# Will this change to a Trainium2 kernel pass its check?

The kernel runs 3 model parts in a row (siglip, confl, internlm) on the 8 cores of one Trainium2 chip. It is written with Tile and Bass and kept as a source tree under src/, which a build step joins into one file. The check builds it, runs it in the instruction-level simulator with the race detector on, and compares the outputs with a reference. The source before the change passes.

## The change

~~~diff
--- a/src/common/exchange.py
+++ b/src/common/exchange.py
@@ -10,4 +10,7 @@
     nc.gpsimd.remote_sem_update_broadcast(s.hello, s.sent, release=[])
 def sent(nc, s):
     nc.gpsimd.wait_ge(s.sent, 16 * s.sends)
+def window(nc, s):
+    sent(nc, s)
+    nc.gpsimd.nop().then_inc(s.window, 1)
 
--- a/src/common/sems.py
+++ b/src/common/sems.py
@@ -3,7 +3,7 @@
 vec_in1 vec_in2 vec_in3 qk_pe qk_dve qk_act v_pe
 v_act v_dve res_pe h1_act h1_dve vec_in cst_dve vec_pe vec_dve rot_pe rot_dve
 rot_act tab_pe tab_dve norm_in glu_pe glu_act glu_dve cv_pe cv_dve cv_tr
-cv_act nb_pe nb_dve ns_dve sent sent0 il_rms il_new il_pt norm_in2 y2_pe y2_act kt_pe kt_act il_pe il_dve il_act il_sq fold_dve il_fold
+cv_act window nb_pe nb_dve ns_dve sent sent0 il_rms il_new il_pt norm_in2 y2_pe y2_act kt_pe kt_act il_pe il_dve il_act il_sq fold_dve il_fold
 fold_pe fold_w fold_k hand_pe y_dve""".split()
 HALVES = ["own_pe", "own_dve", "own_act", "res_in"]
 REMOTE = ["gat0", "gat1", "sct00", "sct01", "sct10", "sct11", "conv", "yout0", "yout1", "yout2", "last", "free", "hello", "rms"]
--- a/src/common/warm.py
+++ b/src/common/warm.py
@@ -2,6 +2,9 @@
     zeros = a["sel"][:, 0, 16:17].broadcast_to([128, 512])
     for _ in range(n):
         nc.tensor.matmul(a.f32(bank), a["ident"][:, :], zeros, start=True, stop=True, skip_group_check=True)
+def shift(nc, a, n, bank):
+    for _ in range(n):
+        nc.tensor.matmul(a.f32(bank, 1), a["ident"][:, :], a["sel"][:, 0, 16:17], start=True, stop=True, skip_group_check=True)
 def table(nc, a, func, i):
     nc.scalar.activation(a["junk"][0:1, i : i + 1], a["ident32"][0:1, 0:1], func)
 
--- a/src/internlm/mix.py
+++ b/src/internlm/mix.py
@@ -35,10 +35,12 @@
                 last = b % n == n - 2 and i == 1
                 x = t.matmul(out[:, b % n : b % n + 2, :], a[f"v{part}"][:, c // 2, i, :], weights[:, b // 2, i, :, :], start=False, stop=last, skip_group_check=True)
         x.then_inc(s.il_pe, 1)
-        nc.vector.wait_ge(s.il_pe, 9 + half)
-        nc.vector.tensor_copy(a["mixI"][:, :, mine], ps.rearrange("p (g b) -> p g b", g=2)).then_inc(s.il_dve, 1)
+        eng, copy, sem = ((nc.vector, nc.vector.tensor_copy, s.il_dve), (nc.scalar, nc.scalar.copy, s.il_act))[half]
+        eng.wait_ge(s.il_pe, 9 + half)
+        copy(a["mixI"][:, :, mine], ps.rearrange("p (g b) -> p g b", g=2)).then_inc(sem, 1)
 def gather(nc, a, s):
-    nc.gpsimd.wait_ge(s.il_dve, 9)
+    nc.gpsimd.wait_ge(s.il_dve, 8)
+    nc.gpsimd.wait_ge(s.il_act, 6)
     exchange.gather(nc, s, a["hall0"][:, :, 0:256], a["mixI"][:, :, :].rearrange("p g b -> p (g b)"), s.gat[0])
 def project(nc, a, s, stream, arrived):
     t, ps = nc.tensor, a.f32(OUT, 256)
@@ -53,6 +55,6 @@
     x.then_inc(s.il_pe, 1)
     nc.vector.wait_ge(s.il_pe, 11)
     nc.vector.tensor_copy(a["y2o"][:, :], ps).then_inc(s.il_dve, 1)
-    nc.gpsimd.wait_ge(s.il_dve, 10)
+    nc.gpsimd.wait_ge(s.il_dve, 9)
     outputs.send_columns(nc, s, a["y2all"], a["y2o"][:, :], s.last)
 
--- a/src/prologue.py
+++ b/src/prologue.py
@@ -44,13 +44,13 @@
     cplan.load(nc, a, stream, ins, cplan.WO)
     cplan.load(nc, a, stream, ins, cplan.PW2)
     nc.sync.wait_ge(s.vec_pe, 4)
-    wait(s.gat[1], 2)
-    keys(0, 2)
+    nc.sync.wait_ge(s.window, 1)
+    keys(0, 3)
     wait(s.sct[0][1], 2)
-    keys(2, 3)
     cplan.load(nc, a, stream, ins, cplan.WQ)
+    keys(3, 4)
     wait(s.sct[1][1], 2)
-    keys(3, 5)
+    keys(4, 5)
     wait(s.sct[0][1], 3)
     keys(5, 7)
     wait(s.gat[1], 4)
--- a/src/schedule.py
+++ b/src/schedule.py
@@ -37,6 +37,7 @@
     warm(nc, a, 3, 2)
     schain.settle(nc, a, s, 1)
     own.launch(nc, a, s, 1, 0, 288)
+    exchange.window(nc, s)
     own.save(nc, a, s, 1, 0, 288)
     fold1()
     warm(nc, a, 7, 2)
@@ -171,9 +172,9 @@
         prologue.bulk(nc, a, s, stream, ins, pid)
         blocks(nc, a, s, stream, vs, vc, full)
         tail(nc, a, s, full)
+        own.rows(nc, a, s, 0, own.place(a, 0, 5, 256))
         mix.values(nc, a, s, stream)
         mix.gather(nc, a, s)
-        own.rows(nc, a, s, 0, own.place(a, 0, 5, 256))
         own.average(nc, a, s, 0, 5)
         chain.final(nc, a, s, 0, 5)
         nc.gpsimd.wait_ge(s.y_dve, 4)
--- a/src/siglip/attn.py
+++ b/src/siglip/attn.py
@@ -1,4 +1,5 @@
 from src.common import attention, gains, mlp
+from src.common.warm import shift
 from src.siglip import chain, ff, plan, qkv
 from src.siglip.config import D, DH
 def run(nc, a, s, stream):
@@ -6,6 +7,7 @@
     k = lambda hd: a["kT"][:, hd, :]
     v = lambda c, hd: a["V"][:, c, hd * DH : hd * DH + DH]
     mix = lambda hd, h: a["mixT"][0:DH, hd, h * 256 : h * 256 + 256]
+    shift(nc, a, 45, 1)
     for sem in (s.qk_dve, s.qk_act):
         nc.tensor.wait_ge(sem, 2)
     def fill():
~~~

## Review

The diff moves the key loads in src/prologue.py from a wait on gat[1] to a new semaphore, window, raised in src/schedule.py between own.launch and own.save. The question for src/prologue.py, the file of that hunk: which waits stood ahead of each piece that keys() loads on the sync queue?

~~~text
$ cat -n src/prologue.py | sed -n '1,80p'
1	from src.common import consts, exchange, gains, vectors
2	from src.common.exchange import ARRIVE
3	from src.confl import plan as cplan
4	from src.internlm import plan as iplan
5	from src.siglip import entry, qkv
6	from src.siglip import plan as splan
7	def first(nc, a, s, stream, ins, vs, vc, vt):
8	    pid = nc.scalar.partition_id()
9	    entry.load(nc, a, s, ins, pid)
10	    splan.vectors(vs, ins)
11	    vectors.load(nc.sync, vs, a["rowS"], s.vec_in, slice(splan.FIRST))
12	    splan.load(nc, a, stream, ins)
13	    consts.make(nc, a, s)
14	    exchange.prepare(nc, s)
15	    cplan.vectors(vc, vt, ins)
16	    iplan.vectors(vc, vt, ins)
17	    cplan.vectors_pid(vc, ins, pid)
18	    vectors.load(nc.sync, vs, a["rowS"], s.vec_in1, slice(splan.FIRST, None))
19	    vectors.load(nc.sync, vt, a["rowT"], s.vec_in3)
20	    vectors.load(nc.sync, vc, a["rowC"], s.vec_in2, slice(-cplan.PIDS))
21	    vectors.load(nc.scalar, vc, a["rowC"], s.vec_in2, slice(-cplan.PIDS, None))
22	    here = nc.sync.partition_id()
23	    nc.tensor.wait_ge(s.con_dve, 1)
24	    return here
25	def first_columns(nc, a, s, vs):
26	    ps = a.f32(7, vs.w)
27	    vectors.columns(nc, a, vs, a["rowS"], ps, (s.vec_in, 16 * splan.FIRST), s.vec_pe, slice(0, 18))
28	    nc.scalar.wait_ge(s.vec_pe, 1)
29	    nc.scalar.copy(a["biasA"][:, :], ps[:, 0:9])
30	    nc.scalar.copy(a["gainA"][:, :], ps[:, 9:18]).then_inc(s.col_act, 1)
31	def small(nc, a, s, stream, ins):
32	    for eng in (nc.scalar, nc.gpsimd):
33	        eng.wait_ge(s.gat[1], ARRIVE)
34	    gains.load(nc.gpsimd, a, s, ins)
35	    splan.load_rows(nc, a, stream, ins)
36	    cplan.load_rows(nc, a, stream, ins)
37	def bulk(nc, a, s, stream, ins, pid):
38	    wait = lambda sem, n: nc.sync.wait_ge(sem, ARRIVE * n)
39	    keys = lambda *r: iplan.keys(nc.sync, a, stream, ins, range(*r))
40	    values = lambda *r: iplan.values(nc.sync, a, stream, ins, range(*r))
41	    wait(s.gat[1], 1)
42	    splan.load_rest(nc, a, s, stream, ins)
43	    cplan.load_first(nc, a, stream, ins)
44	    cplan.load(nc, a, stream, ins, cplan.WO)
45	    cplan.load(nc, a, stream, ins, cplan.PW2)
46	    nc.sync.wait_ge(s.vec_pe, 4)
47	    wait(s.gat[1], 2)
48	    keys(0, 2)
49	    wait(s.sct[0][1], 2)
50	    keys(2, 3)
51	    cplan.load(nc, a, stream, ins, cplan.WQ)
52	    wait(s.sct[1][1], 2)
53	    keys(3, 5)
54	    wait(s.sct[0][1], 3)
55	    keys(5, 7)
56	    wait(s.gat[1], 4)
57	    cplan.load_gated(nc, a, s, ins, pid)
58	    iplan.weights(nc.sync, a, stream, ins)
59	    values(0, 2)
60	    cplan.load_norm(nc, a, s, ins)
61	    wait(s.gat[1], 5)
62	    cplan.load_last(nc.sync, a, stream, ins, cplan.F2UP)
63	    values(2, 3)
64	    wait(s.conv, 1)
65	    cplan.load_last(nc.sync, a, stream, ins, cplan.F2DOWN)
66	    wait(s.sct[1][1], 5)
67	    iplan.last(nc.sync, a, stream, ins)
68	    wait(s.gat[0], 6)
69	    values(3, 4)
70	    wait(s.sct[1][1], 6)
71	    keys(7, 8)
72	    wait(s.gat[1], 7)
73	    values(4, 8)
74	def columns(nc, a, s, vs, vt, vc):
75	    ps = a.f32(7, vs.w)
76	    nc.tensor.wait_ge(s.col_act, 1)
77	    vectors.columns(nc, a, vs, a["rowS"], ps, (s.vec_in1, 16 * (len(vs.loads) - splan.FIRST)), s.vec_pe, slice(18, None))
78	    vectors.keep(nc, ps, a["vecS"][:, 0 : vs.w], (s.vec_pe, 2), s.vec_dve)
79	    for i, (vec, row, sem, out) in enumerate(((vt, "rowT", s.vec_in3, "taps"), (vc, "rowC", s.vec_in2, "vecC"))):
80	        ps = a.f32((2, 4)[i], vec.w)
~~~

In src/prologue.py keys() at line 39 goes to iplan.keys on the sync queue; pieces 0 and 1 stood behind gat[1] at line 47, pieces 2 and 3 behind lines 49 and 52. The diff inserts exchange.window in src/schedule.py. What stands ahead of that point?

~~~text
$ cat -n src/schedule.py | sed -n '1,80p'
1	from concourse import mybir
2	from src import prologue
3	from src.common import exchange, gains, mlp, outputs, own, plan, vectors
4	from src.common.arena import Arena
5	from src.common.exchange import ARRIVE
6	from src.common.sems import Sems
7	from src.common.stream import Stream
8	from src.common.warm import table, warm
9	from src.confl import attn, chain, conv, ff, tables
10	from src.confl import plan as cplan
11	from src.confl import qkv as cqkv
12	from src.internlm import keys, mix, scores, spread
13	from src.internlm import qkv as iqkv
14	from src.siglip import attn as sattn
15	from src.siglip import chain as schain
16	from src.siglip import ff as sff
17	from src.siglip import start
18	ACT = mybir.ActivationFunctionType
19	BF = mybir.dt.bfloat16
20	def blocks(nc, a, s, stream, vs, vc, full):
21	    S, C = (lambda n: a["vecS"][:, vs.col[n] :]), (lambda n: a["vecC"][:, vc.col[n] :])
22	    C1 = lambda n: C(n)[:, 0:1]
23	    key = lambda c: keys.chunk(nc, a, s, stream, c, (4, 7))
24	    got = lambda h, k, factor, seeded=False: chain.collect(nc, a, s, h, k, factor, seeded)
25	    take = lambda h: chain.handover(nc, a, s, h, 1, 288)
26	    go = lambda h, k: chain.settle(nc, a, s, h, k)
27	    out = lambda h, k: own.launch(nc, a, s, h, k, 256)
28	    keep = lambda h, k: own.save(nc, a, s, h, k, 256)
29	    sattn.run(nc, a, s, stream)
30	    table(nc, a, ACT.Gelu_apprx_tanh, 0)
31	    schain.settle(nc, a, s, 0)
32	    gains.add(nc, s, gains.M, (S("b_up")[:, 0:4], a.f32(7, 4)), (S("b_up")[0:26, 4:5], a.f32(7, 5)[0:26, 4:5]))
33	    own.launch(nc, a, s, 0, 0, 288)
34	    own.save(nc, a, s, 0, 0, 288)
35	    schain.collect(nc, a, s, 1)
36	    fold1 = ff.fold(nc, a, s, stream, "f1", gains.F1, 4, cplan.F1UP, C("b_f1up")[:, 0:4])
37	    warm(nc, a, 3, 2)
38	    schain.settle(nc, a, s, 1)
39	    own.launch(nc, a, s, 1, 0, 288)
40	    own.save(nc, a, s, 1, 0, 288)
41	    fold1()
42	    warm(nc, a, 7, 2)
43	    up_bias = S("b_up")[:, 0:5]
44	    sff.up(nc, a, s, stream, 0, up_bias, {})
45	    tables.loaded(nc, s, stream)
46	    tables.expand(nc, a, s, stream, a["taps"])
47	    cqkv.clear(nc, a, s)
48	    sff.down(nc, a, s, stream, 0, {})
49	    sff.up(nc, a, s, stream, 1, up_bias, {3: lambda: take(0), 4: lambda: go(0, 1)})
50	    sff.down(nc, a, s, stream, 1, {1: lambda: out(0, 1)})
51	    table(nc, a, ACT.Silu, 1)
52	    tables.turn(nc, a, s)
53	    warm(nc, a, 3, 4)
54	    up1 = lambda h, hooks: ff.up(nc, a, s, stream, h, "f1", 10 + 4 * h, 3, C("b_f1up"), cplan.F1UP, hooks)
55	    down1 = lambda h, hooks: ff.down(nc, a, s, stream, h, "f1", 10 + 4 * h, (24 + 4 * h, 20 + 4 * h, 4), cplan.F1DOWN, hooks)
56	    up1(0, {2: lambda: take(1), 3: lambda: go(1, 1)})
57	    down1(0, {0: lambda: out(1, 1)})
58	    nc.tensor.wait_ge(s.tab_dve, 3)
59	    key(0)
60	    cqkv.fold(nc, a, s, stream, C("b_q")[:, 0:3])
61	    nc.tensor.wait_ge(s.up_act, 14)
62	    warm(nc, a, 7, 0)
63	    up1(1, {2: lambda: got(0, 2, 0.5), 3: lambda: go(0, 2)})
64	    down1(1, {})
65	    nc.gpsimd.wait_ge(s.sct[1][1], ARRIVE * 3)
66	    out(0, 2)
67	    own.seed(nc, a, s, 1, 2, 256)
68	    key(1)
69	    got(1, 2, 0.5, True)
70	    go(1, 2)
71	    nc.tensor.wait_ge(s.kt_act, 4)
72	    warm(nc, a, 10, 0)
73	    cqkv.project(nc, a, s, stream, 0, 4, C1)
74	    out(1, 2)
75	    cqkv.rotate(nc, a, s, 0)
76	    warm(nc, a, 4, 5)
77	    cqkv.project(nc, a, s, stream, 1, 4, C1)
78	    table(nc, a, ACT.Exp, 2)
79	    cqkv.rotate(nc, a, s, 1)
80	    keep(1, 2)
~~~

Lines 38 to 40 of src/schedule.py put the new window call between the launch and the save for half 1; the end of blocks was not in those lines. src/prologue.py line 39 names iplan.keys, imported from src/internlm/plan.py. Into which stream slots or tiles do the keys and values loads go?

~~~text
$ cat -n src/internlm/plan.py | sed -n '1,70p'
1	KEY = range(40, 48)
2	VAL = range(50, 58)
3	W = range(60, 66)
4	WO = 66
5	KB, KQ, VB = 16, 8, 32
6	def vectors(vec, row, ins):
7	    for t in range(2):
8	        vec.add(f"ilm_g{t}", ins["internlm_g_a"][1024 * t : 1024 * t + 1024], 8)
9	    for n in ("cos", "sin"):
10	        row.add(n, ins[f"internlm_{n}"][0, :], starts=(0, 64))
11	def keys(eng, a, stream, ins, chunks):
12	    src = ins["internlm_k_past"].rearrange("(c b) k (q r) e -> c (b k q) (r e)", b=KB, q=KQ)
13	    for c in chunks:
14	        stream.load(eng, KEY[c], a["kTc"][:, KB * c : KB * c + KB, :].rearrange("p b e -> p (b e)"), src[c, :, :])
15	def values(eng, a, stream, ins, chunks):
16	    for c in chunks:
17	        src = ins["internlm_v_past"][KB * c : KB * c + KB].rearrange("(n z) k (p x) e -> z p (n k) (x e)", z=2, x=2)
18	        part, lo = divmod(KB * c, VB)
19	        for z in range(2):
20	            out = a[f"v{part}"][64 * z : 64 * z + 64, lo // 2 : lo // 2 + KB // 2, :, :].rearrange("p n x e -> p n (x e)")
21	            stream.load(eng, VAL[c] + 100 * (1 - z), out, src[z])
22	def weights(eng, a, stream, ins):
23	    for i, n in enumerate("qkv"):
24	        for t in range(2):
25	            src = ins[f"internlm_w_{n}"][1024 * t : 1024 * t + 1024, :].rearrange("(p c) n -> p c n", c=8)
26	            stream.load(eng, W[2 * i + t], a[f"iw_{n}"][:, 8 * t : 8 * t + 8, :], src)
27	def last(eng, a, stream, ins):
28	    stream.load(eng, WO, a["iw_o"][:, :, :], ins["internlm_w_o"].rearrange("(k p) n -> p k n", p=128))
~~~

Keys of chunk c fill rows 16c to 16c+15 of the tile kTc by src/internlm/plan.py line 14, with VAL and W loads going to v0 onward and iw tiles. By the diff, chunk 2 is now issued ahead of the wait on sct[0][1], and chunk 3 ahead of the one on sct[1][1]. Where is kTc placed, who touches it, and where are the il_act and il_dve semaphores and sent used?

~~~text
$ grep -rnE 'kTc|il_act|il_dve|s\.sent\b|s\.sends|s\.window|"junk|"sel"|sent0' src
src/schedule.py:187:        nc.gpsimd.wait_ge(s.sent0, outputs.ENGINES.bit_count() * 5)
src/internlm/mix.py:22:    t.wait_ge(s.il_dve, 7)
src/internlm/mix.py:23:    t.wait_ge(s.il_act, 5)
src/internlm/mix.py:39:        nc.vector.tensor_copy(a["mixI"][:, :, mine], ps.rearrange("p (g b) -> p g b", g=2)).then_inc(s.il_dve, 1)
src/internlm/mix.py:41:    nc.gpsimd.wait_ge(s.il_dve, 9)
src/internlm/mix.py:55:    nc.vector.tensor_copy(a["y2o"][:, :], ps).then_inc(s.il_dve, 1)
src/internlm/mix.py:56:    nc.gpsimd.wait_ge(s.il_dve, 10)
src/internlm/spread.py:10:    v.transpose(a["hsend1"][:, 0:256].rearrange("p (c t) -> p c t", c=8), y.rearrange("p (q c) -> p c q", c=8)).then_inc(s.il_dve, 1)
src/internlm/spread.py:13:    nc.gpsimd.wait_ge(s.il_dve, 1)
src/internlm/spread.py:16:    s.sends += 1
src/internlm/spread.py:17:    nc.gpsimd.remote_dma_broadcast_einops(a["rms"][:, :], a["rms1"][16:32, :], remote_sem=s.rms, local_sem=s.sent, repeat="R i f -> S (R i) f")
src/internlm/plan.py:14:        stream.load(eng, KEY[c], a["kTc"][:, KB * c : KB * c + KB, :].rearrange("p b e -> p (b e)"), src[c, :, :])
src/internlm/scores.py:14:    t.wait_ge(s.il_dve, 2)
src/internlm/scores.py:17:            t.wait_ge(s.il_dve, 3)
src/internlm/scores.py:21:        x = t.matmul(out[:, b, :], a["kTc"][:, b, :], a["qI"][:, b, :], start=b == 0, stop=b == B - 1, skip_group_check=True)
src/internlm/scores.py:24:    nc.scalar.copy(a["sT"][:, :], ps).then_inc(s.il_act, 1)
src/internlm/scores.py:25:    t.wait_ge(s.il_act, 1)
src/internlm/scores.py:28:    nc.scalar.copy(a["vN"][:, :], a.b16(6, B)).then_inc(s.il_act, 1)
src/internlm/scores.py:29:    t.wait_ge(s.il_act, 2)
src/internlm/scores.py:49:    d.tensor_scalar(m[:, 2:4], m[:, 0:2], scale, -1.0, ALU.mult, ALU.mult).then_inc(s.il_dve, 1)
src/internlm/scores.py:50:    sc.wait_ge(s.il_dve, 4)
src/internlm/scores.py:53:    x.then_inc(s.il_act, 1)
src/internlm/scores.py:55:    d.wait_ge(s.il_act, 4)
src/internlm/scores.py:62:        x.then_inc(s.il_dve, 1)
src/internlm/scores.py:67:    for g, (bank, eng, done) in enumerate(((4, d, s.il_dve), (6, sc, s.il_act))):
src/internlm/scores.py:68:        nc.tensor.wait_ge(s.il_dve, 5 + g)
src/internlm/qkv.py:34:    nc.scalar.copy(a["vT"][:, :], a.f32(7, B)).then_inc(s.il_act, 1)
src/internlm/qkv.py:48:    turn(nc, a, by_group(a.f32(0, 2 * B)), by_group(a["it1"][:, :]), q).then_inc(s.il_dve, 1)
src/internlm/qkv.py:53:    v.tensor_tensor(by_group(a["prod"][:, :]), q, k, ALU.mult).then_inc(s.il_dve, 1)
src/internlm/keys.py:5:    t, out = nc.tensor, a["kTc"][:, plan.KB * c : plan.KB * c + plan.KB, :]
src/common/warm.py:2:    zeros = a["sel"][:, 0, 16:17].broadcast_to([128, 512])
src/common/warm.py:6:    nc.scalar.activation(a["junk"][0:1, i : i + 1], a["ident32"][0:1, 0:1], func)
src/common/outputs.py:14:            nc.gpsimd.remote_dma(out, src, remote_sem=sem, local_sem=s.sent0, pid=to.pnc, routing_id=to.rid, dma_engine_mask=ENGINES)
src/common/outputs.py:21:        nc.gpsimd.remote_dma(every[:, rank, :], src, remote_sem=sem, local_sem=s.sent0, pid=to.pnc, routing_id=to.rid, dma_engine_mask=ENGINES)
src/common/consts.py:7:    ident, sel, gsum, selg, perm, fold = (a[n] for n in ("ident", "sel", "gsum", "selg", "perm", "fold"))
src/common/plan.py:15:    yield chain(0, 2176, ("ident", BF, 128, 128), ("sel", BF, 128, 2, 32), ("gsum", F, 128, 128), ("selg", BF, 4, 128),
src/common/plan.py:16:                ("perm", BF, 128, 128), ("fold", F, 128, 32), ("ident32", F, 128, 128), ("junk", F, 128, 8), ("ones", F, 128, 1), ("parity", F, 128, 2))
src/common/plan.py:55:    yield chain(175584, SLAB, ("kTc", BF, 128, 128, 128))
src/common/vectors.py:20:        t.matmul(ps, a["ident"][:, :], a["sel"][:, 0, 16:17].broadcast_to([128, vec.w]), start=True, stop=True, skip_group_check=True)
src/common/own.py:15:    return (a["selh"], a["selgh"]) if k in DIRECT[h] and k in HALVED else (a["sel"], a["selg"])
(48 lines in all)
~~~

kTc begins at byte 175584 (src/common/plan.py line 55) and is 128 rows of 128 BF values, so each 16-row chunk spans 16*128*2 = 4096 bytes a partition: chunk 2 starts at 183776 and chunk 3 at 187872. Which other tiles in this file, src/common/plan.py, cover those bytes?

~~~text
$ cat -n src/common/plan.py | sed -n '1,72p'
1	from concourse import mybir
2	BF, F = mybir.dt.bfloat16, mybir.dt.float32
3	SLAB = 208896
4	def chain(o, end, *items):
5	    out = {}
6	    for name, dtype, *shape in items:
7	        n = 4 if dtype == F else 2
8	        for s in shape[1:]:
9	            n *= s
10	        out[name] = (o, shape, dtype)
11	        o += -(-n // 32) * 32
12	    assert o <= end, (items[0][0], o, end)
13	    return out
14	def constants():
15	    yield chain(0, 2176, ("ident", BF, 128, 128), ("sel", BF, 128, 2, 32), ("gsum", F, 128, 128), ("selg", BF, 4, 128),
16	                ("perm", BF, 128, 128), ("fold", F, 128, 32), ("ident32", F, 128, 128), ("junk", F, 128, 8), ("ones", F, 128, 1), ("parity", F, 128, 2))
17	    yield chain(208352, 208896, ("ones1", F, 1, 128), ("eps", F, 1, 2, 2))
18	    yield chain(2176, 11072, ("biasA", BF, 128, 9), ("gainA", F, 128, 9), ("vecS", F, 128, 64),
19	                ("vecC", F, 128, 64), ("taps", F, 128, 17), ("brow", BF, 4, 8, 288), ("qkvb", F, 128, 6))
20	def owner():
21	    both = lambda name, dtype, n: ((name + "0", dtype, 128, n), (name + "1", dtype, 128, n))
22	    yield chain(11072, 22528, ("xown", F, 128, 2, 288), *both("xn", BF, 288), *both("tmp", F, 288),
23	                *both("hsend", BF, 288), ("st", F, 128, 2, 6), ("mv", F, 128, 2, 2), ("tot", F, 128, 2, 4), ("nw", F, 128, 2, 8),
24	                *both("y0_", BF, 288), *both("y1_", BF, 256), ("y2", BF, 128, 256),
25	                ("selh", BF, 128, 2, 32), ("selgh", BF, 4, 128))
26	def exchange():
27	    both = lambda name, *shape: ((name + "0", BF, *shape), (name + "1", BF, *shape))
28	    yield chain(22528, 55296, *both("hall", 128, 8, 288), *both("part", 128, 2, 1152), *both("recv", 128, 2, 1152), *both("hid", 128, 5, 256))
29	    yield chain(50176, 55296, ("y2all", BF, 128, 8, 256))
30	    yield chain(31744, 40960, ("h1", BF, 128, 9, 512))
31	    yield chain(50176, 55296, ("x64", BF, 64, 1152))
32	def scratch():
33	    yield chain(55296, 67776, ("qT", BF, 128, 2, 512), ("kT", BF, 128, 2, 512), ("V", BF, 128, 4, 144), ("P", BF, 128, 3, 512),
34	                ("PT", BF, 128, 2, 512), ("mixT", BF, 128, 2, 512), ("sm", F, 128, 4, 4))
35	    yield chain(55296, 67776, ("rowS", BF, 1, 5632))
36	    yield chain(67776, 86272, ("cs", BF, 128, 2, 4, 32), ("cexp", BF, 128, 8, 128), ("cosT", BF, 128, 512), ("sinT", BF, 128, 512),
37	                ("swap", BF, 128, 128), ("diag", BF, 128, 15, 128), ("uT", BF, 128, 526), ("qraw", BF, 128, 512), ("kraw", BF, 128, 512),
38	                ("vraw", BF, 128, 2, 256), ("rt", F, 128, 2, 256), ("sig", F, 128, 2, 256), ("cst", F, 128, 4, 6), ("cmv", F, 128, 4, 2),
39	                ("csq", F, 128, 2, 4), ("ctot", F, 128, 2, 4), ("cstall", F, 128, 8, 8), ("cn", BF, 128, 4, 128))
40	    yield chain(68288, 70336, ("inverse", BF, 128, 3, 128))
41	    yield chain(67776, 86272, ("it1", F, 128, 256), ("it2", F, 128, 128), ("rot", F, 128, 128), ("prod", F, 128, 256), ("vT", BF, 128, 128),
42	                ("vN", BF, 128, 128), ("qI", BF, 128, 128, 2), ("sT", F, 128, 256), ("im", F, 128, 6), ("isum", F, 128, 10),
43	                ("iP", F, 128, 2, 129), ("iPz", BF, 128, 2, 2, 2, 64), ("idiag", BF, 128, 2, 128), ("iPT", BF, 128, 2, 64, 2, 2), ("mixI", BF, 128, 2, 128), ("y2o", BF, 128, 256),
44	                ("rms1", F, 128, 1), ("rms", F, 128, 1), ("rscale", F, 128, 1))
45	def weights():
46	    yield chain(86272, 94464, ("normL", BF, 128, 2, 256), ("gcol", BF, 128, 41), ("bcol", BF, 128, 41), ("gain", F, 128, 41))
47	    yield chain(94880, 128480, ("sw_qkv", BF, 128, 3, 9, 144), ("sw_o", BF, 128, 2, 1152), ("sw_up", BF, 128, 9, 538), ("sw_down", BF, 128, 5, 1152))
48	    yield chain(94464, 102656, ("v0", BF, 128, 16, 2, 128))
49	    yield chain(102656, 110848, ("v1", BF, 128, 16, 2, 128))
50	    yield chain(112096, 128480, ("v2", BF, 128, 16, 2, 128), ("v3", BF, 128, 16, 2, 128))
51	    yield chain(128480, 175584, ("cw_f1up", BF, 128, 8, 512), ("cw_f1down", BF, 128, 4, 1024), ("cw_qkv", BF, 128, 3, 8, 128), ("cw_o", BF, 128, 1, 1024),
52	                ("cw_pw1", BF, 128, 2, 8, 128), ("cw_pw2", BF, 128, 1, 1024), ("cw_f2up", BF, 128, 8, 512), ("cw_f2down", BF, 128, 4, 1024))
53	    yield chain(128480, 144864, ("iw_q", BF, 128, 16, 256), ("iw_k", BF, 128, 16, 128), ("iw_v", BF, 128, 16, 128))
54	    yield chain(144864, 153056, ("iw_o", BF, 128, 16, 256))
55	    yield chain(175584, SLAB, ("kTc", BF, 128, 128, 128))
56	    yield chain(191968, 208352, ("rowT", BF, 1, 2048), ("sg_qkv", BF, 128, 3, 9, 144))
57	    yield chain(191968, 201664, ("sg_up", BF, 128, 9, 538))
58	    yield chain(175584, 191968, ("rowC", BF, 1, 4096))
59	def tables():
60	    for part in (constants, owner, exchange, scratch, weights):
61	        yield from part()
~~~

rowC spans 4096*2 = 8192 bytes from 175584, so it ends at 183776 and covers chunks 0 and 1 only; chunk 3 ends at 191968, where rowT and sg_up begin; sg_qkv follows rowT at 196064. Open hazards: bank 1 under the new shift in src/siglip/attn.py, rowC readers, the sent counter. Which lines in src/siglip use PSUM banks, qk_dve, qk_act, vec_pe or sg weights?

~~~text
$ grep -rnE 'f32\(|b16\(|vec_pe|qk_dve|qk_act|qk_pe|v_dve|v_act|warm\(|sg_|columns|bank' src/siglip
src/siglip/ff.py:6:def columns(w):
src/siglip/ff.py:11:    gains.bias(nc, a, s, gains.M, a.f32(7, 5), columns(a["sw_up"]), [(m, FF[m]) for m in parts], done)
src/siglip/ff.py:13:    w = columns(a["sg_up"])
src/siglip/start.py:4:def run(nc, a, s, stream, cols, columns, finish, small):
src/siglip/start.py:9:    columns()
src/siglip/attn.py:9:    for sem in (s.qk_dve, s.qk_act):
src/siglip/attn.py:15:        nc.tensor.wait_ge(s.qk_dve, 4)
src/siglip/attn.py:21:        nc.tensor.wait_ge(s.v_act, 2)
src/siglip/attn.py:22:        nc.tensor.wait_ge(s.v_dve, 2)
src/siglip/attn.py:29:    gains.scale(nc, a, s, gains.M, lambda c: a["sg_up"][:, c, :], lambda c: a["sw_up"][:, c, :])
src/siglip/attn.py:35:    return mlp.steps(nc, a, s, h, (6 * h, 4 * h, 2 * h), D, lhs, [128, 128], a["sw_o"], ready, stream.at(plan.WO), (1, 4), banks=(2, 3, 0, 1))
src/siglip/qkv.py:16:    t, w, ps, bias = nc.tensor, a["sw_qkv"], a.f32(FOLD, 6), a["biasA"]
src/siglip/qkv.py:28:    nc.vector.tensor_tensor(a["sg_qkv"][:, i, :, :], a["sw_qkv"][:, i, :, :], gain, ALU.mult).then_inc(s.fold_w, 1)
src/siglip/qkv.py:33:        x = nc.scalar.activation(a["sg_qkv"][:, 1, c, :], a["sw_qkv"][:, 1, c, :], ACT.Copy, scale=a["gainA"][:, c : c + 1])
src/siglip/qkv.py:37:    nc.vector.tensor_tensor(a["qkvb"][0:DH, :], a.f32(FOLD, 6)[0:DH, :], cols[0:DH, 0:6], ALU.add).then_inc(s.fold_dve, 1)
src/siglip/qkv.py:39:    t, hall, w = nc.tensor, a[f"hall{h}"], a["sg_qkv"]
src/siglip/qkv.py:47:            t.wait_ge(s.qk_dve, hd + 1)
src/siglip/qkv.py:48:        ps = a.f32(BANKS[g])[0:DH, h * 256 : h * 256 + 256]
src/siglip/qkv.py:51:        x.then_inc(s.qk_pe, 1)
src/siglip/qkv.py:57:        nc.vector.wait_ge(s.qk_pe, 6 * h + hd + 1)
src/siglip/qkv.py:58:        ps, b = a.f32(BANKS[hd])[0:DH, cols], a["qkvb"][0:DH, hd : hd + 1]
src/siglip/qkv.py:59:        nc.vector.tensor_scalar(a["qT"][0:DH, hd, cols], ps, b, SCALE, ALU.add, ALU.mult).then_inc(s.qk_dve, 1)
src/siglip/qkv.py:64:        nc.scalar.wait_ge(s.qk_pe, 5 + hd)
src/siglip/qkv.py:65:        ps, b = a.f32(BANKS[2 + hd])[0:DH, :], a["qkvb"][0:DH, 2 + hd : 3 + hd]
src/siglip/qkv.py:66:        nc.scalar.activation(a["kT"][0:DH, hd, :], ps, ACT.Identity, bias=b).then_inc(s.qk_act, 1)
src/siglip/qkv.py:74:    t, h1, w, ps = nc.tensor, a["h1"], a["sg_qkv"], a.f32(V[u % 2], QKV)
src/siglip/qkv.py:78:        t.wait_ge((s.v_act, s.v_dve)[u % 2], 1)
src/siglip/qkv.py:82:    eng, sem = ((nc.scalar, s.v_act), (nc.vector, s.v_dve))[u % 2]
src/siglip/entry.py:12:        i = nc.tensor.matmul(a.f32(h, W)[32 * g : 32 * g + 32, :], a["ident"][r, r], a["x64"][r, W * g : W * g + W], start=True, stop=True, skip_group_check=True)
src/siglip/entry.py:16:    own.rows(nc, a, s, h, a.f32(h, W))
src/siglip/entry.py:21:        nc.vector.tensor_copy(a["xown"][:, h, 0:W], a.f32(h, W))
~~~

The grep listed src/siglip/qkv.py with BANKS, V and FOLD, src/siglip/attn.py line 35 with banks 2, 3, 0, 1, and src/siglip/entry.py lines 12 to 21, which use a.f32(h, W) and so bank 1 for h of 1. The constants were not shown. Which banks are BANKS, V and FOLD, and which waits of nc.tensor precede the shift in qkv?

~~~text
$ cat -n src/siglip/qkv.py | sed -n '1,80p'
1	from concourse import mybir
2	from src.common import tokens
3	from src.common.exchange import ARRIVE
4	from src.siglip import plan
5	from src.siglip.config import DH, HEADS, K, QKV, SCALE
6	ALU = mybir.AluOpType
7	ACT = mybir.ActivationFunctionType
8	BANKS = (4, 7, 5, 6)
9	V = (2, 4)
10	def clear(nc, a, s):
11	    for n in ("sw_o", "qT", "kT", "mixT"):
12	        x = nc.gpsimd.memset(a[n][64:128, :, :], 0.0)
13	        n in ("sw_o", "mixT") and x.then_inc(s.zero, 1)
14	FOLD = 3
15	def fold(nc, a, s, stream, part):
16	    t, w, ps, bias = nc.tensor, a["sw_qkv"], a.f32(FOLD, 6), a["biasA"]
17	    t.wait_ge(s.col_act, 1)
18	    t.wait_ge(*stream.at(plan.WQ + part))
19	    for hd in range(HEADS):
20	        out = ps[0:DH, 2 * part + hd : 2 * part + hd + 1]
21	        for c in range(K):
22	            x = t.matmul(out, w[:, part, c, hd * DH : hd * DH + DH], bias[:, c : c + 1], start=c == 0, stop=c == K - 1, skip_group_check=True)
23	    part == 2 and x.then_inc(s.fold_pe, 1)
24	def scale(nc, a, s, stream, i):
25	    nc.vector.wait_ge(s.col_act, 1)
26	    nc.vector.wait_ge(*stream.at(plan.WQ + i))
27	    gain = a["gainA"][:, :].unsqueeze(2).broadcast_to([128, K, QKV])
28	    nc.vector.tensor_tensor(a["sg_qkv"][:, i, :, :], a["sw_qkv"][:, i, :, :], gain, ALU.mult).then_inc(s.fold_w, 1)
29	def scale_k(nc, a, s, stream):
30	    nc.scalar.wait_ge(s.col_act, 1)
31	    nc.scalar.wait_ge(*stream.at(plan.WK))
32	    for c in range(K):
33	        x = nc.scalar.activation(a["sg_qkv"][:, 1, c, :], a["sw_qkv"][:, 1, c, :], ACT.Copy, scale=a["gainA"][:, c : c + 1])
34	    x.then_inc(s.fold_k, 1)
35	def biases(nc, a, s, cols):
36	    nc.vector.wait_ge(s.fold_pe, 1)
37	    nc.vector.tensor_tensor(a["qkvb"][0:DH, :], a.f32(FOLD, 6)[0:DH, :], cols[0:DH, 0:6], ALU.add).then_inc(s.fold_dve, 1)
38	def keys(nc, a, s, h, parts):
39	    t, hall, w = nc.tensor, a[f"hall{h}"], a["sg_qkv"]
40	    t.wait_ge(s.gat[h], ARRIVE)
41	    for g in parts:
42	        i, hd = g // 2, g % 2
43	        t.wait_ge(*((s.fold_w, 1), (s.fold_k, 1))[i])
44	        if g == 3 and h == 0:
45	            t.wait_ge(s.own_dve[1], 2)
46	        if h and not i:
47	            t.wait_ge(s.qk_dve, hd + 1)
48	        ps = a.f32(BANKS[g])[0:DH, h * 256 : h * 256 + 256]
49	        for c in range(K):
50	            x = t.matmul(ps, w[:, i, c, hd * DH : hd * DH + DH], tokens.half(hall, c), start=c == 0, stop=c == K - 1, skip_group_check=True)
51	        x.then_inc(s.qk_pe, 1)
52	def keep_q(nc, a, s, h):
53	    nc.vector.wait_ge(s.zero, 2)
54	    nc.vector.wait_ge(s.fold_dve, 1)
55	    cols = slice(h * 256, h * 256 + 256)
56	    for hd in range(HEADS):
57	        nc.vector.wait_ge(s.qk_pe, 6 * h + hd + 1)
58	        ps, b = a.f32(BANKS[hd])[0:DH, cols], a["qkvb"][0:DH, hd : hd + 1]
59	        nc.vector.tensor_scalar(a["qT"][0:DH, hd, cols], ps, b, SCALE, ALU.add, ALU.mult).then_inc(s.qk_dve, 1)
60	def keep_k(nc, a, s):
61	    nc.scalar.wait_ge(s.zero, 2)
62	    nc.scalar.wait_ge(s.fold_dve, 1)
63	    for hd in range(HEADS):
64	        nc.scalar.wait_ge(s.qk_pe, 5 + hd)
65	        ps, b = a.f32(BANKS[2 + hd])[0:DH, :], a["qkvb"][0:DH, 2 + hd : 3 + hd]
66	        nc.scalar.activation(a["kT"][0:DH, hd, :], ps, ACT.Identity, bias=b).then_inc(s.qk_act, 1)
67	def order(nc, a, s, h):
68	    eng, sem = ((nc.scalar, s.h1_act), (nc.vector, s.h1_dve))[h]
69	    out = a["h1"][:, :, h * 256 : h * 256 + 256].rearrange("p c (u r i) -> p c u r i", u=2, r=8)
70	    src = a[f"hall{h}"][:, :, :].rearrange("p r (c u i) -> p c u r i", u=2, i=16)
71	    eng.wait_ge(s.gat[h], ARRIVE)
72	    (eng.tensor_copy if h else eng.copy)(out, src).then_inc(sem, 1)
73	def values(nc, a, s, u):
74	    t, h1, w, ps = nc.tensor, a["h1"], a["sg_qkv"], a.f32(V[u % 2], QKV)
75	    t.wait_ge(s.fold_w, 2)
76	    u % 2 or t.wait_ge(s.h1_dve if u else s.h1_act, 1)
77	    if u > 1:
78	        t.wait_ge((s.v_act, s.v_dve)[u % 2], 1)
79	    for c in range(K):
80	        x = t.matmul(ps, h1[:, c, u * 128 : u * 128 + 128], w[:, 2, c, :], start=c == 0, stop=c == K - 1)
~~~

src/siglip/qkv.py shows BANKS 4, 7, 5, 6, V 2 and 4, FOLD 3, so none is bank 1; waits on the tensor queue include gat[h], own_dve[1] at line 45 and qk_dve. src/siglip/entry.py line 21, printed earlier, has the vector engine read bank 1 for h of 1. In src/siglip/start.py, when is that copy issued against the qkv steps?

~~~text
$ cat -n src/siglip/start.py | sed -n '1,50p'
1	from src.common import own
2	from src.siglip import entry, qkv
3	from src.siglip.config import W
4	def run(nc, a, s, stream, cols, columns, finish, small):
5	    for h in range(2):
6	        entry.statistics(nc, a, s, h)
7	    for h in range(2):
8	        own.average(nc, a, s, h, -1)
9	    columns()
10	    for h in range(2):
11	        entry.settle(nc, a, s, h)
12	        own.launch(nc, a, s, h, -1, W, h == 0)
13	    qkv.clear(nc, a, s)
14	    qkv.scale_k(nc, a, s, stream)
15	    for part in range(3):
16	        qkv.fold(nc, a, s, stream, part)
17	    qkv.scale(nc, a, s, stream, 0)
18	    finish()
19	    qkv.scale(nc, a, s, stream, 2)
20	    entry.residual(nc, a)
21	    qkv.biases(nc, a, s, cols)
22	    qkv.keys(nc, a, s, 0, range(4))
23	    qkv.order(nc, a, s, 0)
24	    small()
25	    qkv.keep_q(nc, a, s, 0)
26	    qkv.keys(nc, a, s, 1, (2, 3))
27	    qkv.keep_k(nc, a, s)
28	    qkv.order(nc, a, s, 1)
~~~

src/siglip/start.py puts entry.residual at line 20, after scale and finish and before biases; the tensor queue after that meets only keys in lines 22 and 26, whose printed waits are gat, fold_w, fold_k and own_dve[1], with qk_dve just for parts 0 and 1 of h 1. In src/siglip/entry.py, is residual the copy at line 21, and does it raise a semaphore?

~~~text
$ cat -n src/siglip/entry.py | sed -n '1,40p'
1	from concourse import bass
2	from src.common import own
3	from src.siglip.config import W
4	def load(nc, a, s, ins, pid):
5	    for t in range(4):
6	        src = ins["siglip_x"][bass.ds(pid * 16 + 128 * t, 16), :]
7	        nc.scalar.dma_start(out=a["x64"][16 * t : 16 * t + 16, :], in_=src).then_inc(s.res_in[t // 2], 16)
8	def statistics(nc, a, s, h):
9	    r = slice(32 * h, 32 * h + 32)
10	    nc.tensor.wait_ge(s.res_in[h], 32)
11	    for g in range(4):
12	        i = nc.tensor.matmul(a.f32(h, W)[32 * g : 32 * g + 32, :], a["ident"][r, r], a["x64"][r, W * g : W * g + W], start=True, stop=True, skip_group_check=True)
13	    own.epsilon(nc, a, h, -1, True)
14	    i.then_inc(s.res_pe, 1)
15	    nc.vector.wait_ge(s.res_pe, h + 1)
16	    own.rows(nc, a, s, h, a.f32(h, W))
17	def settle(nc, a, s, h):
18	    own.normalize(nc, a, s, h, -1, W)
19	def residual(nc, a):
20	    for h in range(2):
21	        nc.vector.tensor_copy(a["xown"][:, h, 0:W], a.f32(h, W))
~~~

In src/siglip/entry.py residual is the copy at line 21, and it raises no semaphore. The diff's hunk at line 171 of src/schedule.py shows bulk and then blocks. Between start.run and sattn.run in src/schedule.py, does any line make the tensor engine wait on the vector engine, what is finish, and where do the ending own.rows and mix.values stand?

~~~text
$ cat -n src/schedule.py | sed -n '125,192p'
125	    up2(0, 1, {})
126	    down2(0, 1, {})
127	    own.seed(nc, a, s, 1, 5, 256)
128	    up2(1, 0, {2: lambda: got(1, 5, 0.5, True)})
129	    def last_norm():
130	        own.average(nc, a, s, 1, 5)
131	        chain.final(nc, a, s, 1, 5)
132	        spread.turn(nc, a, s)
133	    def last_factor():
134	        spread.average(nc, a, s)
135	        spread.factor(nc, a, s)
136	    rest = []
137	    last_norm()
138	    down2(1, 0, {2: last_factor}, rest)
139	    spread.launch(nc, a, s)
140	    key(7)
141	    mix.residual(nc, a, s)
142	    nc.gpsimd.wait_ge(s.gat[1], ARRIVE * 7)
143	    for send in rest:
144	        send()
145	    mix.scatter(nc, a, s)
146	    warm(nc, a, 9, 0)
147	def tail(nc, a, s, full):
148	    outputs.send(nc, s, s.yout1, (full[2], a["y1_1"][:, :], 0))
149	    table(nc, a, ACT.Exp, 5)
150	    iqkv.project(nc, a, s, 7)
151	    iqkv.rotate(nc, a, s)
152	    scores.cached(nc, a, s, lambda: (own.seed(nc, a, s, 0, 5, 256), own.total(nc, a, s, 0, 5, 256)))
153	    scores.softmax(nc, a, s, lambda: own.add(nc, a, s, 0, 5, 256, 0.5))
154	    outputs.arrived(nc.scalar, s.yout1, 1)
155	    nc.scalar.nop().then_inc(s.fin1, 1)
156	def run(tc, ins, outs):
157	    nc = tc.nc
158	    ins = {n: t[(slice(None),) * len(t.shape)] for n, t in ins.items()}
159	    a = Arena(nc, plan.SLAB)
160	    for table in plan.tables():
161	        a.place(table)
162	    s, stream = Sems(tc), Stream(tc)
163	    vs, vc, vt = vectors.Vectors(), vectors.Vectors(), vectors.Vectors()
164	    rows = (outs[0], outs[1][0:256, :], outs[1][256:512, :])
165	    full = [nc.dram_tensor(f"full{i}", list(o.shape), BF) for i, o in enumerate(rows)]
166	    done = {(s.fin, 1): [full[0][:, :]], (s.fin1, 1): [full[2][:, :]], (s.fin3, 1): [full[1][:, :]], (s.fin2, 1): a.listed(None, range(8))}
167	    with tc.tile_critical(name="layers", done=done):
168	        pid = prologue.first(nc, a, s, stream, ins, vs, vc, vt)
169	        start.run(nc, a, s, stream, a["vecS"][:, vs.col["b_q"] :], lambda: prologue.first_columns(nc, a, s, vs), lambda: prologue.columns(nc, a, s, vs, vt, vc),
170	                  lambda: prologue.small(nc, a, s, stream, ins))
171	        prologue.bulk(nc, a, s, stream, ins, pid)
172	        blocks(nc, a, s, stream, vs, vc, full)
173	        tail(nc, a, s, full)
174	        mix.values(nc, a, s, stream)
175	        mix.gather(nc, a, s)
176	        own.rows(nc, a, s, 0, own.place(a, 0, 5, 256))
177	        own.average(nc, a, s, 0, 5)
178	        chain.final(nc, a, s, 0, 5)
179	        nc.gpsimd.wait_ge(s.y_dve, 4)
180	        outputs.send(nc, s, s.yout2, (full[1], a["y1_0"][:, :], 0))
181	        outputs.arrived(nc.scalar, s.yout2, 1)
182	        nc.scalar.nop().then_inc(s.fin3, 1)
183	        mix.project(nc, a, s, stream, 7)
184	        outputs.arrived(nc.sync, s.yout0, 2)
185	        nc.sync.nop().then_inc(s.fin, 1)
186	        exchange.sent(nc, s)
187	        nc.gpsimd.wait_ge(s.sent0, outputs.ENGINES.bit_count() * 5)
188	        nc.gpsimd.wait_ge(s.hello, 16)
189	        outputs.arrived(nc.gpsimd, s.last, 1)
190	        nc.gpsimd.nop().then_inc(s.fin2, 1)
191	    for i in (0, 2, 1):
192	        outputs.store(nc.sync, rows[i], full[i], pid < 1)
~~~

src/siglip/entry.py lines 19 to 21 confirm that residual reads both banks, bank 1 too, with no then_inc. src/schedule.py line 169 makes finish prologue.columns, and between start.run and blocks stands just prologue.bulk; lines 174 to 176 hold the moved tail. Who raises own_dve, how does f32 map banks, and where does own.place put half 0?

~~~text
$ grep -rnE 'own_dve|def (place|rows|average|normalize|launch|f32|send|gather|sent|prepare)|sends|s\.sent|vec_dve|SPAN|BANK|2048|bank|return a\.f32' src/common
src/common/warm.py:1:def warm(nc, a, n, bank):
src/common/warm.py:4:        nc.tensor.matmul(a.f32(bank), a["ident"][:, :], zeros, start=True, stop=True, skip_group_check=True)
src/common/outputs.py:10:def send(nc, s, sem, *parts):
src/common/outputs.py:14:            nc.gpsimd.remote_dma(out, src, remote_sem=sem, local_sem=s.sent0, pid=to.pnc, routing_id=to.rid, dma_engine_mask=ENGINES)
src/common/outputs.py:15:def arrived(eng, sem, sends):
src/common/outputs.py:18:            eng.wait_ge(sem, COUNT * sends)
src/common/outputs.py:19:def send_columns(nc, s, every, src, sem):
src/common/outputs.py:21:        nc.gpsimd.remote_dma(every[:, rank, :], src, remote_sem=sem, local_sem=s.sent0, pid=to.pnc, routing_id=to.rid, dma_engine_mask=ENGINES)
src/common/arena.py:5:BANKS = 8
src/common/arena.py:12:        self.bank = [nc.alloc_psum_tensor(f"bank{i}", [128, 512], F32) for i in range(BANKS)]
src/common/arena.py:13:    def place(self, table):
src/common/arena.py:19:    def listed(self, names, banks, without=()):
src/common/arena.py:21:        return [self.t[n][(slice(None),) * len(self.t[n].shape)] for n in names] + [self.bank[b][:, :] for b in banks]
src/common/arena.py:24:    def f32(self, i, n=512):
src/common/arena.py:25:        return self.bank[i][:, 0:n]
src/common/arena.py:27:        return self.bank[i][:, :].bitcast(BF16)[:, 0:n]
src/common/mlp.py:22:def free(nc, s, bank):
src/common/mlp.py:23:    if bank in s.pieces:
src/common/mlp.py:24:        nc.tensor.wait_ge(*s.pieces.pop(bank))
src/common/mlp.py:25:def steps(nc, a, s, h, n, D, lhs, sizes, w, ready, loaded, dve=(), later=None, banks=(2, 3)):
src/common/mlp.py:33:        bank = banks[(n[0] + q) % len(banks)]
src/common/mlp.py:34:        free(nc, s, bank)
src/common/mlp.py:35:        ps, on_dve = a.f32(bank, cols), q in dve
src/common/mlp.py:36:        s.pieces[bank] = (s.dn_dve, copied(q + 1)[1]) if on_dve else (s.dn_act, copied(q + 1)[0])
src/common/plan.py:56:    yield chain(191968, 208352, ("rowT", BF, 1, 2048), ("sg_qkv", BF, 128, 3, 9, 144))
src/common/own.py:6:BANK = 5
src/common/own.py:10:def place(a, h, k, W):
src/common/own.py:12:        return a.f32(h, W)
src/common/own.py:13:    return a.f32(BANK + h, W) if k in DIRECT[h] else a["xown"][:, h, 0:W]
src/common/own.py:17:    return a.bank[BANK + h][:, 500:502]
src/common/own.py:21:    t, ps, direct = nc.tensor, a.f32(BANK + h, W), k in DIRECT[h]
src/common/own.py:22:    t.wait_ge(s.own_dve[h], 2 * k + 2)
src/common/own.py:29:    t, ps, recv, sel = nc.tensor, a.f32(BANK + h, W), a[f"recv{h}"], ones(a, h, k)[0]
src/common/own.py:40:        v.scalar_tensor_tensor(x, a.f32(BANK + h, W), factor, x, ALU.mult, ALU.add)
src/common/own.py:45:def rows(nc, a, s, h, x):
src/common/own.py:51:    v.scalar_tensor_tensor(mv[:, 1:2], mv[:, 0:1], mv[:, 0:1], mv[:, 1:2], ALU.mult, ALU.add).then_inc(s.own_dve[h], 1)
src/common/own.py:52:def average(nc, a, s, h, k):
src/common/own.py:53:    nc.tensor.wait_ge(s.own_dve[h], 2 * k + 3)
src/common/own.py:60:def normalize(nc, a, s, h, k, W):
src/common/own.py:68:    v.transpose(a[f"hsend{h}"][:, 0:W].rearrange("p (c t) -> p c t", c=K), xn.rearrange("p (q c) -> p c q", c=K)).then_inc(s.own_dve[h], 1)
(57 lines in all)
~~~

src/common/own.py line 51 and line 68 raise own_dve, rows then normalize, so count 2 for half 1 precedes residual; src/common/arena.py line 25 makes f32(1, 1) column 0 of bank 1. The lines did not show who raises sent. For the tail of the diff: which banks, counts and order does src/internlm/mix.py use, against bank 5 or xown of own.place?

~~~text
$ cat -n src/internlm/mix.py | sed -n '1,58p'
1	from src.common import exchange, mlp, outputs
2	from src.common.exchange import ARRIVE
3	from src.common.warm import warm
4	from src.internlm import plan
5	from src.internlm.config import B
6	BANKS = (7, 4)
7	OUT = 0
8	def residual(nc, a, s):
9	    mlp.free(nc, s, 2)
10	    nc.tensor.wait_ge(s.y_dve, 3)
11	    nc.tensor.matmul(a.f32(2, 256), a["perm"][:, :], a["y1_1"][:, :], start=True, stop=True).then_inc(s.y2_pe, 1)
12	    nc.scalar.wait_ge(s.y2_pe, 1)
13	    nc.scalar.copy(a["y2"][:, :], a.f32(2, 256)).then_inc(s.y2_act, 1)
14	    s.pieces[2] = (s.y2_act, 1)
15	def columns(a):
16	    return a["recv1"][:, 0:1, 0:256]
17	def scatter(nc, a, s):
18	    nc.gpsimd.wait_ge(s.y2_act, 1)
19	    exchange.scatter(nc, s, columns(a), a["y2"][:, :].unsqueeze(1), s.free)
20	def values(nc, a, s, stream):
21	    t, n = nc.tensor, B // 2
22	    t.wait_ge(s.il_dve, 7)
23	    t.wait_ge(s.il_act, 5)
24	    weights = a["iPT"][:, :, :, :, :].rearrange("p g n x z -> p n x z g")
25	    for half, bank in enumerate(BANKS):
26	        ps, mine = a.f32(bank, 2 * n), slice(half * n, half * n + n)
27	        out = ps.rearrange("p (g b) -> p b g", g=2)
28	        t.matmul(ps.rearrange("p (g b) -> p g b", g=2), a["vN"][:, :], a["idiag"][:, :, mine], start=True, stop=False, skip_group_check=True)
29	        for b in range(half * n, half * n + n, 2):
30	            part, c = divmod(b, plan.VB)
31	            if b % plan.KB == 0:
32	                for which in (0, 100):
33	                    t.wait_ge(*stream.at(plan.VAL[b // plan.KB] + which))
34	            for i in range(2):
35	                last = b % n == n - 2 and i == 1
36	                x = t.matmul(out[:, b % n : b % n + 2, :], a[f"v{part}"][:, c // 2, i, :], weights[:, b // 2, i, :, :], start=False, stop=last, skip_group_check=True)
37	        x.then_inc(s.il_pe, 1)
38	        nc.vector.wait_ge(s.il_pe, 9 + half)
39	        nc.vector.tensor_copy(a["mixI"][:, :, mine], ps.rearrange("p (g b) -> p g b", g=2)).then_inc(s.il_dve, 1)
40	def gather(nc, a, s):
41	    nc.gpsimd.wait_ge(s.il_dve, 9)
42	    exchange.gather(nc, s, a["hall0"][:, :, 0:256], a["mixI"][:, :, :].rearrange("p g b -> p (g b)"), s.gat[0])
43	def project(nc, a, s, stream, arrived):
44	    t, ps = nc.tensor, a.f32(OUT, 256)
45	    t.wait_ge(*stream.at(plan.WO))
46	    t.wait_ge(s.free, ARRIVE)
47	    t.matmul(ps, a["ident"][:, :], columns(a)[:, 0, :], start=True, stop=False, skip_group_check=True)
48	    warm(nc, a, 10, 1)
49	    t.wait_ge(s.gat[0], ARRIVE * arrived)
50	    for k in range(16):
51	        r, g = divmod(k, 2)
52	        x = t.matmul(ps, a["hall0"][:, r, g * 128 : g * 128 + 128], a["iw_o"][:, k, :], start=False, stop=k == 15, skip_group_check=True)
53	    x.then_inc(s.il_pe, 1)
54	    nc.vector.wait_ge(s.il_pe, 11)
55	    nc.vector.tensor_copy(a["y2o"][:, :], ps).then_inc(s.il_dve, 1)
56	    nc.gpsimd.wait_ge(s.il_dve, 10)
57	    outputs.send_columns(nc, s, a["y2all"], a["y2o"][:, :], s.last)
~~~

src/internlm/mix.py uses banks 7 and 4 for the two halves; its counts stay consistent, il_dve 7 to 8 then 9, il_act 5 to 6. The moved own.rows touches bank 5 or xown by src/common/own.py lines 10 to 13, not 7 or 4. The sent hazard remains unread.

## Verdict

1. Bank 1 weighs most. The change issues 45 matmuls into a.f32(1, 1), column 0 of bank 1 (src/common/arena.py 24-25), ahead of the qk_dve and qk_act waits in src/siglip/attn.py. entry.residual (src/siglip/entry.py 19-21) has the vector engine copy bank 1 into xown and raises nothing. It is issued at src/siglip/start.py line 20. Before, the qk_dve wait of 2 ordered that copy, since keep_q follows it on the vector engine. Now the tensor engine has passed keys(0) and keys(1, (2, 3)), whose waits are gat, fold_w 1, fold_k 1 and own_dve[1] 2 (src/siglip/qkv.py 40-47). own_dve[1] reaches 2 in normalize, before residual; fold_w 1 comes from scale(0), also before. The copy and the matmuls stay unordered: the hazard should fire.
2. Keys: chunks 2 and 3 lie at 183776 to 191968, between rowC's end and rowT and sg_qkv (src/common/plan.py 55-58). Chunks 0 and 1 keep the vec_pe wait of 4; its increments were not all read, so that guard is likely sound.
3. Tail: il_dve 8 and il_act 6, then il_dve 9, fit src/internlm/mix.py 22-56; own.rows uses bank 5 or xown, mix uses 7 and 4.
4. window: the sent bookkeeping was not read; a block there is open but unlikely.

Forecast: data race.

## The check

~~~text
tile_stack_siglip_confl_internlm.py: 42 modules, 1671 lines
E   concourse.bass_interp.WorkerRaceCondition: Worker process crashed during simulation: 1 (exit code 1), 2 (exit code 1), 3 (exit code 1), 4 (exit code 1), 5 (exit code 1), 6 (exit code 1), 7 (exit code 1), 8 (exit code 1)
E   Worker 1 raised bass_rust.PsumBankConflict: PSUM bank conflict (core 0): PE WRITE(bank1) and the earlier DVE READ(bank1) both use PSUM bank 1, partitions 0-31, and nothing orders them: the earlier instruction is DVE instruction #48 and engine PE is only synchronized with DVE instructions through #45. Two engines may not access one 2048-byte PSUM bank within the same 32-partition quadrant at the same time, reads included and whether or not their bytes overlap (here partitions 0-127 on DVE and 0-127 on PE): the bank is one single-ported RAM per partition and the hardware does not arbitrate. On trn2 the NEFF runs to completion and NRT reports TRAINIUM_NC_ERROR_TYPE_PSUM_COLLISION (NRT_EXEC_COMPLETED_WITH_ERR, code 1004), a colliding read can return corrupted data and a colliding Activation or DVE write is mostly dropped; measured for every pairing of a PE write, an Activation read or write and a DVE read or write in one block, clean across quadrants and across banks. Order the two with a semaphore wait, or put them on different banks. (neuron-cc's scheduler fences such pairs, in a p
E   Prior Instruction I-521 : DVE TensorCopy out=[dt.float32@timed_kernel/xown_113_set+288:[[576, 128], [1, 288]]] in=[dt.float32@bank1_set:[[512, 128], [1, 288]]]  layer=timed_kernel
E   Current Instruction I-730 :  PE Matmult out=[dt.float32@bank1_set:[[512, 128], [1, 1]]] in=[dt.bfloat16@timed_kernel/sel_95_set+16:[[64, 128], [1, 1]], dt.bfloat16@timed_kernel/ident_94_set:[[128, 128], [1, 128]]] start_tensor_calc=True stop_tensor_calc=True tile_size=(128, 128) tile_position=(0, 0)  layer=timed_kernel
E   Prior READ AP: PhysicalAccessPattern(ap=[[512, 128], [1, 288]], offset=0, dtype=dt.float32, dynamic_ap_info=None, memref='bank1', memsetref='bank1_set', shape_register=None, bass_ap=None)
E   Current WRITE AP: PhysicalAccessPattern(ap=[[512, 128], [1, 1]], offset=0, dtype=dt.float32, dynamic_ap_info=None, memref='bank1', memsetref='bank1_set', shape_register=None, bass_ap=None)
E   Prior Instruction Traceback:
E     File "test_sim_stack_siglip_confl_internlm.py", line 1161, in test_tile_stack_siglip_confl_internlm
E       _rtest()
E     File "test_sim_stack_siglip_confl_internlm.py", line 867, in test_tile_stack_siglip_confl_internlm
E       _ret = tile_stack_siglip_confl_internlm_kernel(tc, ins, outs)
E     File "src/main.py:6, in tile_stack_siglip_confl_internlm_kernel
E       schedule__run(tc, ins, outs)
E     File "src/schedule.py:170, in schedule__run
E       siglip_start__run(nc, a, s, stream, a["vecS"][:, vs.col["b_q"] :], lambda: prologue__first_columns(nc, a, s, vs), lambda: prologue__columns(nc, a, s, vs, vt, vc),
E     File "src/siglip/start.py:20, in siglip_start__run
E       siglip_entry__residual(nc, a)
E     File "src/siglip/entry.py:21, in siglip_entry__residual
E       nc.vector.tensor_copy(a["xown"][:, h, 0:siglip_config__W], a.f32(h, siglip_config__W))
E   Current Instruction Traceback:
E     File "test_sim_stack_siglip_confl_internlm.py", line 1161, in test_tile_stack_siglip_confl_internlm
E       _rtest()
E     File "test_sim_stack_siglip_confl_internlm.py", line 867, in test_tile_stack_siglip_confl_internlm
E       _ret = tile_stack_siglip_confl_internlm_kernel(tc, ins, outs)
E     File "src/main.py:6, in tile_stack_siglip_confl_internlm_kernel
E       schedule__run(tc, ins, outs)
E     File "src/schedule.py:173, in schedule__run
E       schedule__blocks(nc, a, s, stream, vs, vc, full)
E     File "src/schedule.py:29, in schedule__blocks
E       siglip_attn__run(nc, a, s, stream)
E     File "src/siglip/attn.py:10, in siglip_attn__run
E       common_warm__shift(nc, a, 45, 1)
E     File "src/common/warm.py:7, in common_warm__shift
E       nc.tensor.matmul(a.f32(bank, 1), a["ident"][:, :], a["sel"][:, 0, 16:17], start=True, stop=True, skip_group_check=True)
E   (The other workers' errors are in this exception's `raised`, and on stderr.)
1 failed
~~~

## Finding the cause

The check answered with a PSUM bank conflict: the tensor matmul of shift at src/siglip/attn.py line 10 writes bank 1 and nothing orders it after the vector copy at src/siglip/entry.py line 21. biases raises fold_dve after that copy on the vector engine. Who raises fold_dve over src, who waits on it, and who touches qk_dve and sends?

~~~text
$ grep -rnE 'fold_dve|qk_dve|s\.sends|sent\(|window|fold_pe' src
src/prologue.py:47:    nc.sync.wait_ge(s.window, 1)
src/schedule.py:40:    exchange.window(nc, s)
src/schedule.py:187:        exchange.sent(nc, s)
src/internlm/spread.py:16:    s.sends += 1
src/common/own.py:76:        exchange.sent(nc, s)
src/common/exchange.py:3:    s.sends += 1
src/common/exchange.py:6:    s.sends += 1
src/common/exchange.py:9:    s.sends += 1
src/common/exchange.py:11:def sent(nc, s):
src/common/exchange.py:12:    nc.gpsimd.wait_ge(s.sent, 16 * s.sends)
src/common/exchange.py:13:def window(nc, s):
src/common/exchange.py:14:    sent(nc, s)
src/common/exchange.py:15:    nc.gpsimd.nop().then_inc(s.window, 1)
src/common/sems.py:3:vec_in1 vec_in2 vec_in3 qk_pe qk_dve qk_act v_pe
src/common/sems.py:6:cv_act window nb_pe nb_dve ns_dve sent sent0 il_rms il_new il_pt norm_in2 y2_pe y2_act kt_pe kt_act il_pe il_dve il_act il_sq fold_dve il_fold
src/common/sems.py:7:fold_pe fold_w fold_k hand_pe y_dve""".split()
src/siglip/attn.py:11:    for sem in (s.qk_dve, s.qk_act):
src/siglip/attn.py:17:        nc.tensor.wait_ge(s.qk_dve, 4)
src/siglip/qkv.py:23:    part == 2 and x.then_inc(s.fold_pe, 1)
src/siglip/qkv.py:36:    nc.vector.wait_ge(s.fold_pe, 1)
src/siglip/qkv.py:37:    nc.vector.tensor_tensor(a["qkvb"][0:DH, :], a.f32(FOLD, 6)[0:DH, :], cols[0:DH, 0:6], ALU.add).then_inc(s.fold_dve, 1)
src/siglip/qkv.py:47:            t.wait_ge(s.qk_dve, hd + 1)
src/siglip/qkv.py:54:    nc.vector.wait_ge(s.fold_dve, 1)
src/siglip/qkv.py:59:        nc.vector.tensor_scalar(a["qT"][0:DH, hd, cols], ps, b, SCALE, ALU.add, ALU.mult).then_inc(s.qk_dve, 1)
src/siglip/qkv.py:62:    nc.scalar.wait_ge(s.fold_dve, 1)
~~~

The grep shows src/siglip/qkv.py line 37 raising fold_dve and lines 54 and 62 waiting on it. src/siglip/attn.py line 10 is where the conflict's second access is issued. What else of attn.py follows the shift, and at which place could a wait on a later vector increment stand?

~~~text
$ cat -n src/siglip/attn.py | sed -n '1,45p'
1	from src.common import attention, gains, mlp
2	from src.common.warm import shift
3	from src.siglip import chain, ff, plan, qkv
4	from src.siglip.config import D, DH
5	def run(nc, a, s, stream):
6	    q = lambda hd, t: a["qT"][:, hd, t * 128 : t * 128 + 128]
7	    k = lambda hd: a["kT"][:, hd, :]
8	    v = lambda c, hd: a["V"][:, c, hd * DH : hd * DH + DH]
9	    mix = lambda hd, h: a["mixT"][0:DH, hd, h * 256 : h * 256 + 256]
10	    shift(nc, a, 45, 1)
11	    for sem in (s.qk_dve, s.qk_act):
12	        nc.tensor.wait_ge(sem, 2)
13	    def fill():
14	        qkv.keys(nc, a, s, 1, (0, 1))
15	        qkv.keep_q(nc, a, s, 1)
16	    def values():
17	        nc.tensor.wait_ge(s.qk_dve, 4)
18	        for u in range(2):
19	            qkv.values(nc, a, s, u)
20	    def rest():
21	        for u in range(2, 4):
22	            qkv.values(nc, a, s, u)
23	        nc.tensor.wait_ge(s.v_act, 2)
24	        nc.tensor.wait_ge(s.v_dve, 2)
25	    half0 = project(nc, a, s, stream, 0)
26	    attention.run(nc, a, s, 0, q, k, v, mix, lambda hd: a["qkvb"][0:DH, 4 + hd : 5 + hd], DH, 0, fill, {0: [values], 1: [rest], 8: half0[0:3], 9: half0[3:6]})
27	    mlp.down(project(nc, a, s, stream, 1), {})
28	    chain.loaded(nc, s, stream)
29	    gains.keep(nc, a, s)
30	    nc.vector.wait_ge(*stream.at(plan.UP))
31	    gains.scale(nc, a, s, gains.M, lambda c: a["sg_up"][:, c, :], lambda c: a["sw_up"][:, c, :])
32	    chain.collect(nc, a, s, 0, lambda: ff.fold(nc, a, s, stream, (0, 1), False))
33	    ff.fold(nc, a, s, stream, (2, 3, 4), True)
34	def project(nc, a, s, stream, h):
35	    lhs = lambda m, u: a["mixT"][:, m, h * 256 + u * 128 : h * 256 + u * 128 + 128]
36	    ready = [(s.at_x, 2 * h + 1), (s.at_x, 2 * h + 2)]
37	    return mlp.steps(nc, a, s, h, (6 * h, 4 * h, 2 * h), D, lhs, [128, 128], a["sw_o"], ready, stream.at(plan.WO), (1, 4), banks=(2, 3, 0, 1))
~~~

src/siglip/attn.py has the shift at line 10, ahead of the qk_dve and qk_act waits at lines 11 and 12. The hazard on window was left open for want of lines. In src/common/exchange.py, how is sent raised, and for which count in s.sends does window wait?

~~~text
$ cat -n src/common/exchange.py | sed -n '1,50p'
1	ARRIVE = 16
2	def gather(nc, s, out, src, sem):
3	    s.sends += 1
4	    return nc.gpsimd.remote_dma_broadcast_einops(out, src, remote_sem=sem, local_sem=s.sent, repeat="R p f -> S p R f")
5	def scatter(nc, s, out, src, sem):
6	    s.sends += 1
7	    return nc.gpsimd.remote_dma_broadcast_einops(out, src, remote_sem=sem, local_sem=s.sent, rearrange="R (S i) u f -> S (R i) u f")
8	def prepare(nc, s):
9	    s.sends += 1
10	    nc.gpsimd.remote_sem_update_broadcast(s.hello, s.sent, release=[])
11	def sent(nc, s):
12	    nc.gpsimd.wait_ge(s.sent, 16 * s.sends)
13	def window(nc, s):
14	    sent(nc, s)
15	    nc.gpsimd.nop().then_inc(s.window, 1)
~~~

src/siglip/qkv.py line 37 is the single raiser of fold_dve in the grep over all of src/, on the vector engine behind entry.residual; the listed waits are lines 54 and 62 there. In src/common/exchange.py lines 3, 6 and 9 count the sends; lines 11 to 15 have gpsimd wait for sent to reach 16 times that count and then raise window. Does a tensor wait on fold_dve in src/siglip/attn.py cure the conflict while keeping the shift early?

The message names a PSUM bank conflict on bank 1: the vector read at src/siglip/entry.py line 21 (called from src/siglip/start.py line 20) and the tensor write of common.warm.shift, called at src/siglip/attn.py line 10. The vector instruction is #48, while the tensor engine is synchronized with that engine through #45. The copy raises nothing; the first vector increment issued after it is fold_dve in src/siglip/qkv.py line 37, and the tensor engine meets an increment later than the copy first at the qk_dve wait in src/siglip/attn.py lines 11 and 12. The change put its 45 matmuls ahead of that wait, so they may run while the residual is still being read from bank 1. A wait on fold_dve ahead of the shift orders the two.

~~~diff
--- a/src/siglip/attn.py
+++ b/src/siglip/attn.py
@@ -7,6 +7,7 @@
     k = lambda hd: a["kT"][:, hd, :]
     v = lambda c, hd: a["V"][:, c, hd * DH : hd * DH + DH]
     mix = lambda hd, h: a["mixT"][0:DH, hd, h * 256 : h * 256 + 256]
+    nc.tensor.wait_ge(s.fold_dve, 1)
     shift(nc, a, 45, 1)
     for sem in (s.qk_dve, s.qk_act):
         nc.tensor.wait_ge(sem, 2)
~~~

The bank 1 conflict should go, since fold_dve of 1 follows both residual copies on the vector engine, and the check likely passes. The shift still runs ahead of the qk_dve and qk_act waits, and the key loads and the tail stay as changed.

~~~text
tile_stack_siglip_confl_internlm.py: 42 modules, 1672 lines
Relative error of output 0 in the simulator: 3.753e-03
Relative error of output 1 in the simulator: 5.231e-03
Relative error of output 2 in the simulator: 6.570e-03
1 passed
~~~

## Why

entry.residual (src/siglip/entry.py, lines 19 to 21) has the vector engine copy PSUM bank 1 into xown and raises no semaphore. The change put shift, 45 tensor matmuls into bank 1, at src/siglip/attn.py line 10, ahead of the wait for qk_dve to reach 2. The check stopped with PsumBankConflict: the copy was vector instruction #48, and the tensor engine was synchronized through #45. A tensor wait for fold_dve to reach 1 before shift, with the rest of the change kept, let the check pass; biases raises fold_dve on the vector engine after the copy.

In these versions the check passed where tensor writes to bank 1 following the residual copy stood behind a tensor wait on a later vector increment (qk_dve originally, fold_dve in the patch), and failed where they stood ahead.

Read before the verdict: src/prologue.py:1-80, src/schedule.py:1-80, src/internlm/plan.py:1-70, src/common/plan.py:1-72, src/siglip/qkv.py:1-80, src/siglip/start.py:1-50, src/siglip/entry.py:1-40, src/schedule.py:125-192, src/internlm/mix.py:1-58.
